# Will this change to a Trainium2 kernel pass its check?

The kernel runs 3 model parts in a row (pythia1b, helium, granmoe) on the 8 cores of one Trainium2 chip. It is written with Tile and Bass and kept as a source tree under src/, which a build step joins into one file. The check builds it, runs it in the instruction-level simulator with the race detector on, and compares the outputs with a reference. The source before the change passes.

## The change

~~~diff
--- a/src/common/vectors.py
+++ b/src/common/vectors.py
@@ -10,6 +10,8 @@
     for row, name in ((0, "helium_g_m"), (8, "granmoe_g_a")):
         v = k.ins[name].rearrange("(r c) -> r c", c=OWN)
         count.mark(k.act.dma_start(out=k.a["rows_rms"][row : row + v.shape[0], :], in_=v))
+    for n, name in enumerate(("cos", "sin")):
+        count.mark(k.act.dma_start(out=k.a["trig_raw"][:, :, n, :], in_=k.ins["pythia1b_" + name].rearrange("(n p) e -> p n e", p=P)))
 def load_rest(k):
     count, raw = k.small["rest"], k.a["bias_raw"]
     for name, column in (("b_q", B_Q), ("b_k", B_K)):
@@ -19,7 +21,6 @@
         v = k.ins["pythia1b_" + name].rearrange("(p j) -> p j", p=P)
         count.mark(k.sp.dma_start(out=raw[:, column : column + width], in_=v))
     for n, name in enumerate(("cos", "sin")):
-        count.mark(k.sp.dma_start(out=k.a["trig_raw"][:, :, n, :], in_=k.ins["pythia1b_" + name].rearrange("(n p) e -> p n e", p=P)))
         count.mark(k.sp.dma_start(out=k.a["g_trig"][:, n, :], in_=k.ins["granmoe_" + name].broadcast_to([P, 32])))
     own = k.ins["pythia1b_x"][:, bass.ds(k.sp.partition_id() * OWN, OWN)].rearrange("(n p) d -> p n d", p=96)
     count.mark(k.sp.dma_start(out=k.a["x_own"], in_=own))
--- a/src/pythia1b/prompt.py
+++ b/src/pythia1b/prompt.py
@@ -13,7 +13,8 @@
     warm(k, 40)
     norm.emit(k)
     vectors.spread_gains(k)
-    warm(k, 18)
+    rope.tables(k)
+    warm(k, 8)
 def projections(k):
     filled = {}
     for n in spread.ROW_ORDER:
@@ -41,7 +42,6 @@
     filled = {}
     up(0)
     up(1)
-    rope.tables(k)
     swapped = [rope.swap(k, name, bank, made[0]) for name, bank, made in (("q_t", 2, k.q_made), ("k_t", 3, k.k_made))]
     for name, bank, mark in (("q_t", 2, swapped[0]), ("k_t", 3, swapped[1])):
         k.turned.append(rope.turn(k, name, bank, mark))
--- a/src/pythia1b/rope.py
+++ b/src/pythia1b/rope.py
@@ -2,9 +2,9 @@
 from src.common.shapes import P, T
 from src.pythia1b.config import ROWS
 def tables(k):
-    k.bank(0)
-    k.hold(k.pe, k.small["rest"].now())
-    out = k.a.bf16(0, 64, 2, T)
+    k.bank(5)
+    k.hold(k.pe, k.small["gains"].now())
+    out = k.a.bf16(5, 64, 2, T)
     for n in range(ROWS):
         for which in range(2):
             for half in range(2):
@@ -12,7 +12,7 @@
                 last = k.pe.transpose(cols, k.a["trig_raw"][:, n, which, :], k.a["ident"])
     k.hold(k.act, k.done("pe", last))
     k.tables_made = k.done("act", k.act.copy(k.a["rope_tab"], out))
-    k.release(0, k.tables_made)
+    k.release(5, k.tables_made)
 def swap(k, name, bank, ready):
     k.bank(bank)
     k.hold(k.pe, ready)
~~~

## Review

The diff moves the trig_raw loads from the sp queue under the rest count to the act queue under the gains count, and moves rope.tables from bank 0 to bank 5, earlier. The first question is what src/common/vectors.py sets around that hunk: which count each load marks and who waits on gains.

~~~text
$ cat -n src/common/vectors.py | sed -n '1,70p'
1	from concourse import bass
2	from src.common.kit import ALU
3	from src.common.shapes import OWN, P
4	from src.pythia1b.plan import B_DOWN, B_K, B_O, B_OUT, B_Q, B_UP, B_V
5	def load_gains(k):
6	    count = k.small["gains"]
7	    for n, name in enumerate(("g_a", "b_a", "g_m", "b_m")):
8	        v = k.ins["pythia1b_" + name].rearrange("(r c) -> r c", c=1024)
9	        count.mark(k.act.dma_start(out=k.a["rows_ln"][2 * n : 2 * n + 2, :], in_=v))
10	    for row, name in ((0, "helium_g_m"), (8, "granmoe_g_a")):
11	        v = k.ins[name].rearrange("(r c) -> r c", c=OWN)
12	        count.mark(k.act.dma_start(out=k.a["rows_rms"][row : row + v.shape[0], :], in_=v))
13	def load_rest(k):
14	    count, raw = k.small["rest"], k.a["bias_raw"]
15	    for name, column in (("b_q", B_Q), ("b_k", B_K)):
16	        v = k.ins["pythia1b_" + name].rearrange("(t p) -> p t", p=P)
17	        count.mark(k.sp.dma_start(out=raw[:, column : column + 2], in_=v, allow_slow_non_contiguous=True))
18	    for name, column, width in (("b_v", B_V, 2), ("b_up", B_UP, 8), ("b_o", B_O, 2), ("b_down", B_DOWN, 2)):
19	        v = k.ins["pythia1b_" + name].rearrange("(p j) -> p j", p=P)
20	        count.mark(k.sp.dma_start(out=raw[:, column : column + width], in_=v))
21	    for n, name in enumerate(("cos", "sin")):
22	        count.mark(k.sp.dma_start(out=k.a["trig_raw"][:, :, n, :], in_=k.ins["pythia1b_" + name].rearrange("(n p) e -> p n e", p=P)))
23	        count.mark(k.sp.dma_start(out=k.a["g_trig"][:, n, :], in_=k.ins["granmoe_" + name].broadcast_to([P, 32])))
24	    own = k.ins["pythia1b_x"][:, bass.ds(k.sp.partition_id() * OWN, OWN)].rearrange("(n p) d -> p n d", p=96)
25	    count.mark(k.sp.dma_start(out=k.a["x_own"], in_=own))
26	def spread_gains(k):
27	    k.bank(3)
28	    k.hold(k.pe, k.small["gains"].now())
29	    out, column = k.a.bf16(3, P, 88), 0
30	    for name, rows, lanes in (("rows_ln", 8, 8), ("rows_rms", 12, 2)):
31	        source = k.a[name].rearrange("r (q j) -> r j q", j=lanes)
32	        for j in range(lanes):
33	            first = column + rows * j
34	            last = k.pe.transpose(out[:, first : first + rows], source[:, j, :], k.a["ident"][:rows, :rows])
35	        column += rows * lanes
36	    k.hold(k.act, k.done("pe", last))
37	    for first, width, lanes in ((0, 64, 8), (64, 24, 2)):
38	        sorted_in = k.a["gains"][:, first : first + width].rearrange("p (r j) -> p j r", j=lanes)
39	        last = k.act.copy(sorted_in, out[:, first : first + width].rearrange("p (j r) -> p j r", j=lanes))
40	    k.gains_made = k.done("act", last)
41	    k.release(3, k.gains_made)
42	def widen_biases(k):
43	    raw, wide = k.a["bias_raw"], k.a["bias"]
44	    k.hold(k.pool, k.small["rest"].now())
45	    k.settle("pool", k.pool.tensor_copy(wide[:, :B_OUT], raw[:, :B_OUT]))
46	    total = k.pool.tensor_tensor(wide[:, B_OUT:], wide[:, B_O:B_DOWN], wide[:, B_DOWN:B_OUT], ALU.add)
47	    k.biases_made = k.done("pool", total)
~~~

The lines show spread_gains holds pe on gains.now() at line 28, and load_gains runs on act while load_rest runs on sp. What does src/pythia1b/prompt.py, the second file in the diff, put before and after rope.tables in its new and old places, and which calls touch banks 5 and 0?

~~~text
$ cat -n src/pythia1b/prompt.py | sed -n '1,80p'
1	from src.common import vectors
2	from src.common.shapes import P
3	from src.granmoe import prepare
4	from src.pythia1b import attend, mlp, norm, project, rope, spread
5	UP_BANKS = (6, 7, 0, 2, 3, 4, 7, 0)
6	def warm(k, count, bank=0):
7	    for _ in range(count):
8	        k.pe.matmul(k.a.f32(bank, P, P), k.a["ident"], k.a["ones"], start=True, stop=True)
9	def front(k):
10	    k.h_a_ready, k.h_m_ready, k.hid_ready, k.turned = [None] * 16, [None] * 16, {}, []
11	    vectors.widen_biases(k)
12	    k.act.preload_act_table_set("natural_log_exp_and_others")
13	    warm(k, 40)
14	    norm.emit(k)
15	    vectors.spread_gains(k)
16	    warm(k, 18)
17	def projections(k):
18	    filled = {}
19	    for n in spread.ROW_ORDER:
20	        for pair in range(2):
21	            filled[pair] = spread.transpose(k, n, pair)
22	        warm(k, 4)
23	    for pair in range(8):
24	        spread.evacuate(k, pair, filled[pair])
25	        for d in (2 * pair, 2 * pair + 1):
26	            project.values(k, d)
27	            if d == 15:
28	                k.v_filled = k.done("pe", k.v_last)
29	            last = project.channels(k, "w_q", d, project.Q_BANK)
30	            if d == 15:
31	                k.q_filled = k.done("pe", last)
32	            last = project.channels(k, "w_k", d, project.K_BANK)
33	        if pair < 6:
34	            for n in spread.ROW_ORDER:
35	                filled[pair + 2] = spread.transpose(k, n, pair + 2)
36	    k.k_filled = k.done("pe", last)
37	    project.evacuate(k)
38	def attention_and_up(k):
39	    def up(f):
40	        filled[f] = mlp.up(k, f, 1, UP_BANKS[f])
41	    filled = {}
42	    up(0)
43	    up(1)
44	    rope.tables(k)
45	    swapped = [rope.swap(k, name, bank, made[0]) for name, bank, made in (("q_t", 2, k.q_made), ("k_t", 3, k.k_made))]
46	    for name, bank, mark in (("q_t", 2, swapped[0]), ("k_t", 3, swapped[1])):
47	        k.turned.append(rope.turn(k, name, bank, mark))
48	    up(2)
49	    up(3)
50	    banks = (4, 5, 1)
51	    scored = [attend.scores(k, n, banks[n]) for n in range(3)]
52	    powers = [attend.softmax(k, n, banks[n], scored[n]) for n in range(3)]
53	    divided = [attend.divide(k, n, powers[n]) for n in range(3)]
54	    k.act.preload_act_table_set("gelu_apprx_tanh_and_others")
55	    k.softmax_done = divided[-1]
56	    up(4)
57	    up(5)
58	    for f in range(6):
59	        mlp.gelu(k, f, 1, UP_BANKS[f], filled[f])
60	    copied = [attend.transpose(k, m, (5, 1, 6)[m], divided[-1]) for m in range(3)]
61	    up(6)
62	    up(7)
63	    for e in range(2):
64	        attend.mix(k, e, 2 + e, copied[-1])
65	    for f in (6, 7):
66	        mlp.gelu(k, f, 1, UP_BANKS[f], filled[f])
67	def down_second_half(k):
68	    steps = prepare.fold_weights(k)
69	    for d in range(16):
70	        bank = 4 + d % 4
71	        mlp.keep_part(k, d, "send_b", bank, mlp.down(k, d, 1, bank))
72	        if d > 1:
73	            for _ in range(1 + d % 2):
74	                next(steps, None)
75	    k.parts_b = (k.now("act"), k.now("dve"))
~~~

The new place is after spread_gains (line 15) and ahead of projections; warm matmuls in prompt.py use bank 0, and banks 4 and 5 serve attention later. How does src/common/kit.py, imported in vectors.py, define bank, hold, done, release and the count objects behind k.small?

~~~text
$ cat -n src/common/kit.py | sed -n '1,80p'
1	from concourse import mybir
2	from src.common.order import ENGINES, Bank, Count, Section, hold
3	from src.common.stream import Stream
4	ALU = mybir.AluOpType
5	ACT = mybir.ActivationFunctionType
6	class Kit:
7	    def __init__(self, tc, arena, ins, outs):
8	        self.tc, self.nc, self.a, self.ins, self.outs = tc, tc.nc, arena, ins, outs
9	        self.pe, self.act, self.dve = tc.nc.tensor, tc.nc.scalar, tc.nc.vector
10	        self.pool, self.sp = tc.nc.gpsimd, tc.nc.sync
11	        self.counts = {name: Count(self, "count_" + name) for name in ENGINES}
12	        self.banks = [Bank(b) for b in range(8)]
13	        self.section, self.seen = None, {}
14	        self.stream = Stream(self)
15	        self.small = {name: Count(self, "small_" + name, step=16) for name in ("gains", "rest")}
16	        self.loaded, self.ports = {}, {}
17	    def all_counts(self):
18	        return [*self.counts.values(), *self.stream.slots, *self.small.values()]
19	    def open(self, name, ends=("pe", "act", "dve")):
20	        return Section(self, name, ends)
21	    def hold(self, engine, *marks):
22	        hold(self, engine, marks)
23	    def done(self, engine, inst):
24	        return self.counts[engine].mark(inst)
25	    def settle(self, engine, inst):
26	        mark = self.done(engine, inst)
27	        self.hold(getattr(self, engine), mark)
28	        return mark
29	    def now(self, engine):
30	        return self.counts[engine].now()
31	    def bank(self, number):
32	        self.hold(self.pe, *self.banks[number].free)
33	        self.banks[number].free = ()
34	    def release(self, number, *marks):
35	        self.banks[number].free += marks
~~~

Lines 31 to 35 of kit.py show that bank waits on the marks released for that bank and then empties them; lines 2, 21 and 22 show that hold goes through src/common/order.py. In src/pythia1b/rope.py from the diff, which engine reads rope_tab and by which mark does it wait on tables_made?

~~~text
$ cat -n src/pythia1b/rope.py | sed -n '1,50p'
1	from src.common.kit import ALU
2	from src.common.shapes import P, T
3	from src.pythia1b.config import ROWS
4	def tables(k):
5	    k.bank(0)
6	    k.hold(k.pe, k.small["rest"].now())
7	    out = k.a.bf16(0, 64, 2, T)
8	    for n in range(ROWS):
9	        for which in range(2):
10	            for half in range(2):
11	                cols = out[32 * half : 32 * half + 32, which, n * P : (n + 1) * P]
12	                last = k.pe.transpose(cols, k.a["trig_raw"][:, n, which, :], k.a["ident"])
13	    k.hold(k.act, k.done("pe", last))
14	    k.tables_made = k.done("act", k.act.copy(k.a["rope_tab"], out))
15	    k.release(0, k.tables_made)
16	def swap(k, name, bank, ready):
17	    k.bank(bank)
18	    k.hold(k.pe, ready)
19	    return k.done("pe", k.pe.matmul(k.a.f32(bank, 64, T), k.a["turn"], k.a[name][0:64, 0, :], start=True, stop=True))
20	def turn(k, name, bank, swapped):
21	    tab, tmp, v = k.a["rope_tab"], k.a["rope_tmp"], k.a[name][0:64, 0, :]
22	    k.hold(k.dve, swapped, k.tables_made, k.now("dve"))
23	    k.dve.tensor_tensor(tmp[:, 0, :], v, tab[:, 0, :], ALU.mult)
24	    read = k.done("dve", k.dve.tensor_tensor(tmp[:, 1, :], k.a.f32(bank, 64, T), tab[:, 1, :], ALU.mult))
25	    k.release(bank, read)
26	    k.hold(k.dve, read)
27	    return k.done("dve", k.dve.tensor_tensor(v, tmp[:, 0, :], tmp[:, 1, :], ALU.add))
~~~

The bank rule in kit.py lines 31 to 35 and the names in the diff set what must be traced. Across the whole of src/, where are trig_raw, rope_tab, rows_ln, ident, tables_made, small counts and the load calls placed, used or waited on?

~~~text
$ grep -rnE 'trig_raw|rope_tab|rows_ln|tables_made|small\[|load_gains|load_rest|g_trig|rows_rms|"ident"|bias_raw' src
src/schedule.py:36:    vectors.load_gains(k)
src/schedule.py:43:    vectors.load_rest(k)
src/common/consts.py:9:    ("ident", "const", 1856, (P, P), BF16, "front", "final"),
src/common/consts.py:20:    k.settle("pool", pool.memset(a["ident"], 0.0))
src/common/consts.py:21:    diagonal(k, a["ident"], 0, 1.0)
src/common/vectors.py:5:def load_gains(k):
src/common/vectors.py:6:    count = k.small["gains"]
src/common/vectors.py:9:        count.mark(k.act.dma_start(out=k.a["rows_ln"][2 * n : 2 * n + 2, :], in_=v))
src/common/vectors.py:12:        count.mark(k.act.dma_start(out=k.a["rows_rms"][row : row + v.shape[0], :], in_=v))
src/common/vectors.py:13:def load_rest(k):
src/common/vectors.py:14:    count, raw = k.small["rest"], k.a["bias_raw"]
src/common/vectors.py:22:        count.mark(k.sp.dma_start(out=k.a["trig_raw"][:, :, n, :], in_=k.ins["pythia1b_" + name].rearrange("(n p) e -> p n e", p=P)))
src/common/vectors.py:23:        count.mark(k.sp.dma_start(out=k.a["g_trig"][:, n, :], in_=k.ins["granmoe_" + name].broadcast_to([P, 32])))
src/common/vectors.py:28:    k.hold(k.pe, k.small["gains"].now())
src/common/vectors.py:30:    for name, rows, lanes in (("rows_ln", 8, 8), ("rows_rms", 12, 2)):
src/common/vectors.py:34:            last = k.pe.transpose(out[:, first : first + rows], source[:, j, :], k.a["ident"][:rows, :rows])
src/common/vectors.py:43:    raw, wide = k.a["bias_raw"], k.a["bias"]
src/common/vectors.py:44:    k.hold(k.pool, k.small["rest"].now())
src/common/fold.py:4:        last = k.pe.matmul(out, k.a["ident"], recv[:, r, :], start=False, stop=r == CORES - 1, skip_group_check=True)
src/common/fold.py:12:            last = k.pe.transpose(out[:, n, j, :], k.a[own][:, j, n * 96 : (n + 1) * 96], k.a["ident"])
src/pythia1b/spread.py:15:        last = k.pe.transpose(out[:, d % 2, n * P : (n + 1) * P], x[:, d // LANES, d % LANES, :], k.a["ident"])
src/pythia1b/rope.py:6:    k.hold(k.pe, k.small["rest"].now())
src/pythia1b/rope.py:12:                last = k.pe.transpose(cols, k.a["trig_raw"][:, n, which, :], k.a["ident"])
src/pythia1b/rope.py:14:    k.tables_made = k.done("act", k.act.copy(k.a["rope_tab"], out))
src/pythia1b/rope.py:15:    k.release(0, k.tables_made)
src/pythia1b/rope.py:21:    tab, tmp, v = k.a["rope_tab"], k.a["rope_tmp"], k.a[name][0:64, 0, :]
src/pythia1b/rope.py:22:    k.hold(k.dve, swapped, k.tables_made, k.now("dve"))
src/pythia1b/plan.py:21:    ("rope_tab", "act", 16896, (64, 2, T), BF16, "front", "attend"),
src/pythia1b/plan.py:37:    ("rows_ln", "const", 4096, (8, 1024), BF16, "front", "front"),
src/pythia1b/plan.py:38:    ("rows_rms", "const", 6144, (12, OWN), BF16, "front", "front"),
src/pythia1b/plan.py:39:    ("bias_raw", "const", 864, (P, 20), BF16, "front", "final"),
src/pythia1b/plan.py:47:    ("trig_raw", "const", 1472, (P, 3, 2, 32), BF16, "front", "front"),
src/pythia1b/prompt.py:8:        k.pe.matmul(k.a.f32(bank, P, P), k.a["ident"], k.a["ones"], start=True, stop=True)
src/pythia1b/finish.py:8:    k.hold(k.pe, k.small["rest"].now())
src/pythia1b/finish.py:14:            last = k.pe.matmul(tokens, x, k.a["ident"][:96, :96], start=j == n == 0, stop=j == n == 1, skip_group_check=True)
src/pythia1b/attend.py:13:    return k.done("pe", k.pe.matmul(out[:, n * P : keys], k.a["ident"], k.a["causal"], start=False, stop=True))
src/pythia1b/attend.py:35:        last = k.pe.transpose(out[:, n * P : (n + 1) * P], k.a["probs"][:, n, m * P : (m + 1) * P], k.a["ident"])
src/granmoe/project.py:15:    k.pe.matmul(out.rearrange("p (i j t) -> p i j t", i=4, j=2), k.a["ident"], tiles, start=True, stop=False)
src/granmoe/project.py:18:        last = k.pe.matmul(out, k.a["ident"], k.a["recv_x"][:, r, :], start=False, stop=r == CORES - 1)
src/granmoe/plan.py:19:    ("g_trig", "const", 3264, (P, 2, 32), BF16, "front", "final"),
(46 lines in all)
~~~

The grep shows rope_tab at act offset 16896 in src/pythia1b/plan.py line 21, trig_raw at const offset 1472 in line 47, and turn holding dve on tables_made at rope.py line 22. Which other tiles of plan.py lie over the bytes of rope_tab in region act, and during which sections?

~~~text
$ cat -n src/pythia1b/plan.py | sed -n '1,65p'
1	from src.common.arena import BF16, F32
2	from src.common.shapes import HALF, OWN, P, T, TILES
3	BUFFERS = [
4	    ("x", "w1", 0, (P, 3, 2048), BF16, "front", "front"),
5	    ("w_v", "w1", 12288, (P, 2, 2048), BF16, "front", "qk"),
6	    ("w_q", "w1", 20480, (P, 2, 2048), BF16, "front", "qk"),
7	    ("w_k", "w1", 28672, (P, 2, 2048), BF16, "front", "qk"),
8	    ("h_a", "w1", 36864, (P, TILES, T), BF16, "front", "qk"),
9	    ("h_m", "w1", 49152, (P, TILES, T), BF16, "front", "up"),
10	    ("w_up", "w2", 0, (P, 2, 8192), BF16, "front", "up"),
11	    ("w_o", "w3", 0, (P, 2, 2048), BF16, "front", "down_a"),
12	    ("w_down", "w3", 8192, (P, 8, 2048), BF16, "front", "down_a"),
13	    ("hid", "act", 0, (P, 8, T), BF16, "attend", "down_a"),
14	    ("q_t", "act", 6144, (P, 2, T), BF16, "qk", "attend"),
15	    ("k_t", "act", 7680, (P, 2, T), BF16, "qk", "attend"),
16	    ("junk", "act", 12288, (P, 2048), BF16, "front", "front"),
17	    ("v_r", "act", 13824, (P, 3, OWN), BF16, "qk", "attend"),
18	    ("probs", "act", 11520, (P, 3, T), BF16, "attend", "attend"),
19	    ("probs_t", "act", 9216, (P, 3, T), BF16, "attend", "attend"),
20	    ("mix_t", "act", 15360, (P, 2, T), BF16, "attend", "down_a"),
21	    ("rope_tab", "act", 16896, (64, 2, T), BF16, "front", "attend"),
22	    ("rope_tmp", "act", 18432, (64, 2, T), F32, "qk", "attend"),
23	    ("send_b", "act", 21504, (P, TILES, HALF), BF16, "down_b", "fold"),
24	    ("recv_b", "act", 27648, (P, 8, 2 * HALF), BF16, "down_b", "fold"),
25	    ("send_a", "act", 6144, (P, TILES, HALF), BF16, "down_a", "gate_up"),
26	    ("recv_a", "act", 33792, (P, 8, 2 * HALF), BF16, "down_b", "gate_up"),
27	    ("own_b", "act", 12288, (P, 2, HALF), BF16, "fold", "hdown"),
28	    ("own_a", "act", 13440, (P, 2, HALF), BF16, "fold", "gate_up"),
29	    ("fold_tmp", "act", 20480, (P, HALF), F32, "fold", "gate_up"),
30	    ("recv_y", "act", 39936, (P, 8, 2 * HALF), BF16, "down_b", "decode"),
31	    ("piece_b", "act", 16896, (96, 2, OWN), BF16, "fold", "gate_up"),
32	    ("piece_a", "act", 17920, (96, 2, OWN), BF16, "fold", "gate_up"),
33	    ("x_own", "act", 66176, (96, 4, OWN), BF16, "front", "gate_up"),
34	    ("rows_b", "w3", 0, (96, 2, 2048), BF16, "fold", "gate_up"),
35	    ("rows_a", "w3", 8192, (96, 2, 2048), BF16, "fold", "gate_up"),
36	    ("gains", "const", 0, (P, 88), F32, "front", "final"),
37	    ("rows_ln", "const", 4096, (8, 1024), BF16, "front", "front"),
38	    ("rows_rms", "const", 6144, (12, OWN), BF16, "front", "front"),
39	    ("bias_raw", "const", 864, (P, 20), BF16, "front", "final"),
40	    ("bias", "const", 928, (P, 20), F32, "front", "final"),
41	    ("stats", "const", 1024, (P, 2, 4, 6), F32, "front", "front"),
42	    ("moments", "const", 1312, (P, 2, 2), F32, "front", "front"),
43	    ("norm_scale", "const", 1344, (P, 3), F32, "front", "front"),
44	    ("act_sums", "const", 1376, (P, 4), F32, "front", "front"),
45	    ("row_max", "const", 1408, (P, 3, 2), F32, "front", "attend"),
46	    ("row_sum", "const", 1440, (P, 3, 2), F32, "front", "attend"),
47	    ("trig_raw", "const", 1472, (P, 3, 2, 32), BF16, "front", "front"),
48	]
49	GAIN_A, BIAS_A, GAIN_M, BIAS_M, GAIN_H, GAIN_G = 0, 16, 32, 48, 64, 80
50	B_Q, B_K, B_V, B_UP, B_O, B_DOWN, B_OUT = 0, 2, 4, 6, 14, 16, 18
~~~

rope.py lines 5 to 15 show the bank and hold sequence, and schedule.py lines 36 and 43 issue the two loads. In src/schedule.py, in which order do load_gains, load_rest, front and the rest run?

~~~text
$ cat -n src/schedule.py | sed -n '1,75p'
1	from src.common import consts, exchange, store, vectors
2	from src.common.exchange import arrival
3	from src.common.fold import rows_from_tiles
4	from src.granmoe import body as g_body
5	from src.granmoe import finish as g_finish
6	from src.granmoe import load as g_load
7	from src.granmoe import prepare, project
8	from src.helium import body as h_body
9	from src.helium import load as h_load
10	from src.pythia1b import finish, load, prompt, second
11	def run(k):
12	    with k.open("constants", ends=("pool",)):
13	        consts.emit(k)
14	        prepare.constants(k)
15	    with k.open("stack") as section:
16	        layer_one(k)
17	        layer_two(k)
18	        layer_three(k)
19	        section.finish("w_o w_down", k.down_a_done)
20	        section.finish("x w_v w_q w_k h_a h_m", k.up_done)
21	        section.finish("w_gate", k.gate_up_done)
22	        store.rows_landed(k, section, "rows_b", "rows_b", arrival(k, "x"))
23	        section.finish("rows_a", k.piece_a)
24	    store.prompt_rows(k, 1, "rows_b")
25	    with k.open("rows") as section:
26	        store.rows_landed(k, section, "rows_a", "rows_a")
27	    store.prompt_rows(k, 0, "rows_a")
28	    with k.open("final"):
29	        g_finish.fold(k, 1)
30	        exchange.all_sent(k)
31	    store.decoded(k)
32	    with k.open("last") as section:
33	        store.rows_landed(k, section, "rows_h", "rows_h")
34	    store.helium_rows(k)
35	def layer_one(k):
36	    vectors.load_gains(k)
37	    k.stream.feed(load.prompt(k))
38	    projections = load.projections(k)
39	    k.stream.feed(projections[:1], k.loaded["x0"])
40	    k.stream.feed(projections[1:2], k.loaded["x1"])
41	    up = load.up(k)
42	    k.stream.feed(projections[2:] + up[:2])
43	    vectors.load_rest(k)
44	    k.stream.feed(up[2:] + load.out(k) + g_load.projections(k) + g_load.past(k, "k_past", "k_past"))
45	    prompt.front(k)
46	    prompt.projections(k)
47	    up = h_load.up_low(k) + h_load.up_high(k)
48	    k.stream.feed(h_load.gate(k) + up[:1], k.k_filled)
49	    prompt.attention_and_up(k)
50	    k.hold(k.pool, k.softmax_done)
51	    project.clear(k)
52	    prompt.down_second_half(k)
53	    exchange.scatter_parts(k, "part_b", "send_b", "recv_b", *k.parts_b)
54	    second.turn_keys(k)
55	    exchange.signal(k, "turned", k.keys_read)
56	    k.stream.feed(up[1:2], arrival(k, "part_b"), exchange.sent(k, "part_b"))
57	    prepare.repeat_keys(k)
58	    k.folded_b = finish.fold(k, 1, "b", 4)
59	    exchange.gather(k, "y", exchange.flat(k.a["own_b"]), k.a["recv_y"], k.folded_b, arrival(k, "turned"))
60	    second.up_first_half(k)
61	    k.stream.feed(up[2:] + h_load.down(k), arrival(k, "y"), exchange.sent(k, "y"), k.up_done)
62	    second.down_first_half(k)
63	    k.stream.feed(g_load.past(k, "v_past", "v_stage") + g_load.output(k), k.down_a_done)
64	    exchange.scatter_parts(k, "part_a", "send_a", "recv_a", *k.parts_a)
65	def layer_two(k):
66	    h_body.gate_and_up(k)
67	    exchange.to_root(k, [exchange.rows_job(k, "rows_b", "piece_b", "rows_b", k.piece_b, arrival(k, "part_a"))])
68	    exchange.signal(k, "gated", k.gate_up_done)
69	    h_body.down_first(k)
70	    exchange.gather(k, "x", k.a["send_x"], k.a["recv_x"], k.shared, k.parts_cleared)
71	    h_body.down_lane(k, 0)
72	    exchange.scatter_lane(k, "part_h0", "send_h", 0, "recv_h0", *k.parts_h, arrival(k, "gated"))
73	    k.values_made = [prepare.sort_values(k, engine, lane) for engine, lane in (("dve", 0), ("dve", 1), ("act", 2))]
74	    h_body.down_lane(k, 1)
75	    k.values_made.append(prepare.sort_values(k, "act", 3))
~~~

plan.py shows junk at act 12288 with 2048 BF16 columns, so it ends at 16384, below rope_tab at 16896; schedule.py lines 36 to 49 run load_gains first, then front, projections and attention_and_up. prompt.py lines 26 to 37 call project next, so how does src/pythia1b/project.py acquire its banks and does bank 5 belong to it?

~~~text
$ cat -n src/pythia1b/project.py | sed -n '1,60p'
1	from src.common.kit import ACT, ALU
2	from src.common.shapes import OWN, P, T, TILES, by_tile
3	from src.pythia1b.config import LANES, ROWS
4	from src.pythia1b.plan import B_K, B_Q
5	Q_BANK, K_BANK = 2, 4
6	def values(k, d):
7	    w = by_tile(k.a["w_v"], LANES)
8	    if d == 0:
9	        k.bank(0)
10	        k.bank(1)
11	    k.hold(k.pe, k.h_a_ready[d], k.loaded[f"w_v{d // 8}"])
12	    pair, single = k.a.f32(0, P, 2, OWN), k.a.f32(1, P, OWN)
13	    for n in range(ROWS):
14	        out = pair[:, n, :] if n < 2 else single
15	        k.v_last = k.pe.matmul(out, k.a["h_a"][:, d, n * P : (n + 1) * P], w[:, d, :], start=d == 0 and n != 1, stop=d == TILES - 1, skip_group_check=True)
16	def channels(k, name, d, bank):
17	    w = by_tile(k.a[name], LANES)
18	    k.hold(k.pe, k.loaded[f"{name}{d // 8}"])
19	    for e in range(2):
20	        if d == 0:
21	            k.bank(bank + e)
22	        last = k.pe.matmul(k.a.f32(bank + e, P, T), w[:, d, e * P : (e + 1) * P], k.a["h_a"][:, d, :], start=d == 0, stop=d == TILES - 1)
23	    return last
24	def evacuate(k):
25	    k.q_made, k.k_made = [None] * 2, [None] * 2
26	    k.hold(k.act, k.q_filled, k.biases_made)
27	    k.hold(k.dve, k.k_filled, k.biases_made)
28	    for e in range(2):
29	        bias = k.a["bias"][:, B_Q + e : B_Q + e + 1]
30	        k.q_made[e] = k.done("act", k.act.activation(k.a["q_t"][:, e, :], k.a.f32(Q_BANK + e, P, T), ACT.Identity, bias=bias, scale=1.0))
31	        k.release(Q_BANK + e, k.q_made[e])
32	        bias = k.a["bias"][:, B_K + e : B_K + e + 1]
33	        k.k_made[e] = k.done("dve", k.dve.tensor_scalar(k.a["k_t"][:, e, :], k.a.f32(K_BANK + e, P, T), bias, None, ALU.add))
34	        k.release(K_BANK + e, k.k_made[e])
35	    k.hold(k.act, k.v_filled)
36	    k.act.copy(k.a["v_r"][:, 0:2, :], k.a.f32(0, P, 2, OWN))
37	    k.v_ready = k.done("act", k.act.copy(k.a["v_r"][:, 2, :], k.a.f32(1, P, OWN)))
38	    k.release(0, k.v_ready)
39	    k.release(1, k.v_ready)
~~~

kit.py line 2 imports Bank, Count, Section and hold from src/common/order.py, and finish.py line 8 is the remaining pe wait on rest that the grep showed. In order.py, how does hold skip waits already seen, how does now() of a count rise, and what does Section order at its ends?

~~~text
$ cat -n src/common/order.py | sed -n '1,80p'
1	from typing import NamedTuple
2	ENGINES = ("pe", "act", "dve", "pool", "sp")
3	class Mark(NamedTuple):
4	    sem: object
5	    value: int
6	    section: str | None
7	class Count:
8	    def __init__(self, k, name, step=1):
9	        self.k, self.sem, self.step, self.value = k, k.tc.alloc_semaphore(name), step, 0
10	    def mark(self, inst):
11	        inst.then_inc(self.sem, self.step)
12	        self.value += self.step
13	        return self.now()
14	    def now(self):
15	        return Mark(self.sem, self.value, self.k.section.name)
16	class Bank:
17	    def __init__(self, number):
18	        self.number, self.free = number, ()
19	class Section:
20	    def __init__(self, k, name, ends):
21	        self.k, self.name, self.ends, self.finished = k, name, ends, {}
22	    def finish(self, names, *marks):
23	        for name in names.split():
24	            self.finished[name] = marks
25	    def __enter__(self):
26	        k = self.k
27	        assert k.section is None
28	        k.section, k.seen = self, {}
29	        for count in k.all_counts():
30	            count.value = 0
31	        for bank in k.banks:
32	            bank.free = ()
33	        k.a.touched.clear()
34	        k.loaded.clear()
35	        self.done = {}
36	        k.tc.no_sync_barrier()
37	        self.critical = k.tc.tile_critical(name=self.name, done=self.done)
38	        self.critical.__enter__()
39	        return self
40	    def __exit__(self, kind, value, trace):
41	        k = self.k
42	        if kind is None:
43	            self.list_done()
44	        k.section = None
45	        stop = self.critical.__exit__(kind, value, trace)
46	        if kind is None:
47	            k.tc.no_sync_barrier()
48	        return stop
49	    def list_done(self):
50	        k = self.k
51	        ends = [k.counts[name].now() for name in self.ends if k.counts[name].value]
52	        lists = {(m.sem, m.value): [] for marks in self.finished.values() for m in marks}
53	        free = {f"bank{b.number}": b.free for b in k.banks}
54	        for name in sorted(k.a.touched):
55	            marks = self.finished.get(name) or free.get(name) or ends
56	            for mark in marks:
57	                assert mark.section == self.name, f"{name}: finished at a mark of section {mark.section}"
58	                lists.setdefault((mark.sem, mark.value), []).append(k.a.whole(name))
59	        for c in k.all_counts():
60	            if c.value:
61	                lists.setdefault((c.sem, c.value), [])
62	        self.done.update(lists)
63	def hold(k, engine, marks):
64	    for mark in marks:
65	        if mark is None:
66	            continue
67	        assert mark.section in (None, k.section.name), f"a mark of section {mark.section} is waited for in {k.section.name}"
68	        key = (id(engine), id(mark.sem))
69	        if k.seen.get(key, 0) < mark.value:
70	            engine.wait_ge(mark.sem, mark.value)
71	            k.seen[key] = mark.value
~~~

project.py lines 19 to 34 take bank 5 through k.bank(K_BANK + e) at d 0 and release it; order.py lines 63 to 71 skip a mark that is None, and a mark whose value is no more than the one k.seen keeps for that engine and semaphore (0 if none). Open hazards: bank 5 in spread, rope_tab's bytes in other plans, lost rest and v_ready waits. Which banks does src/pythia1b/spread.py take, with k.bank, just after tables?

~~~text
$ cat -n src/pythia1b/spread.py | sed -n '1,60p'
1	from src.common.kit import ACT, ALU
2	from src.common.shapes import P, T
3	from src.pythia1b.config import LANES
4	from src.pythia1b.plan import BIAS_A, BIAS_M, GAIN_A, GAIN_M
5	ROW_ORDER = (0, 2, 1)
6	def bank_of(pair):
7	    return 6 + pair % 2
8	def transpose(k, n, pair):
9	    k.hold(k.pe, k.normed[n])
10	    if n == ROW_ORDER[0]:
11	        k.bank(bank_of(pair))
12	    out = k.a.bf16(bank_of(pair), P, 2, T)
13	    x = k.a["x"][:, n, :].rearrange("p (i q j) -> p i j q", i=2, j=LANES)
14	    for d in (2 * pair, 2 * pair + 1):
15	        last = k.pe.transpose(out[:, d % 2, n * P : (n + 1) * P], x[:, d // LANES, d % LANES, :], k.a["ident"])
16	    return k.done("pe", last)
17	def evacuate(k, pair, filled):
18	    out, g = k.a.bf16(bank_of(pair), P, 2, T), k.a["gains"]
19	    k.hold(k.dve, filled, k.gains_made)
20	    for d in (2 * pair, 2 * pair + 1):
21	        gain, bias = g[:, GAIN_A + d : GAIN_A + d + 1], g[:, BIAS_A + d : BIAS_A + d + 1]
22	        k.h_a_ready[d] = k.done("dve", k.dve.tensor_scalar(k.a["h_a"][:, d, :], out[:, d % 2, :], gain, bias, ALU.mult, ALU.add))
23	    k.hold(k.act, k.h_a_ready[2 * pair + 1])
24	    for d in (2 * pair, 2 * pair + 1):
25	        gain, bias = g[:, GAIN_M + d : GAIN_M + d + 1], g[:, BIAS_M + d : BIAS_M + d + 1]
26	        k.h_m_ready[d] = k.done("act", k.act.activation(k.a["h_m"][:, d, :], out[:, d % 2, :], ACT.Identity, bias=bias, scale=gain))
27	    k.release(bank_of(pair), k.h_m_ready[2 * pair + 1])
~~~

spread.py lines 6 to 11 use banks 6 and 7 alone for transpose, so bank 5 is clear of them. plan.py does not show other plans. Across src/, which tiles placed in act or at const 1000 to 1999 are alive in front, which code names trig tiles, and which sites call k.bank?

~~~text
$ grep -rnE 'trig|"act", [0-9]+.*"front"|"const", 1[0-9]{3},|k\.bank\(' src
src/common/consts.py:9:    ("ident", "const", 1856, (P, P), BF16, "front", "final"),
src/common/vectors.py:22:        count.mark(k.sp.dma_start(out=k.a["trig_raw"][:, :, n, :], in_=k.ins["pythia1b_" + name].rearrange("(n p) e -> p n e", p=P)))
src/common/vectors.py:23:        count.mark(k.sp.dma_start(out=k.a["g_trig"][:, n, :], in_=k.ins["granmoe_" + name].broadcast_to([P, 32])))
src/common/vectors.py:27:    k.bank(3)
src/common/fold.py:7:    k.bank(bank)
src/pythia1b/spread.py:11:        k.bank(bank_of(pair))
src/pythia1b/mlp.py:9:    k.bank(bank)
src/pythia1b/mlp.py:24:    k.bank(bank)
src/pythia1b/project.py:9:        k.bank(0)
src/pythia1b/project.py:10:        k.bank(1)
src/pythia1b/project.py:21:            k.bank(bank + e)
src/pythia1b/rope.py:5:    k.bank(0)
src/pythia1b/rope.py:12:                last = k.pe.transpose(cols, k.a["trig_raw"][:, n, which, :], k.a["ident"])
src/pythia1b/rope.py:17:    k.bank(bank)
src/pythia1b/plan.py:16:    ("junk", "act", 12288, (P, 2048), BF16, "front", "front"),
src/pythia1b/plan.py:21:    ("rope_tab", "act", 16896, (64, 2, T), BF16, "front", "attend"),
src/pythia1b/plan.py:33:    ("x_own", "act", 66176, (96, 4, OWN), BF16, "front", "gate_up"),
src/pythia1b/plan.py:41:    ("stats", "const", 1024, (P, 2, 4, 6), F32, "front", "front"),
src/pythia1b/plan.py:42:    ("moments", "const", 1312, (P, 2, 2), F32, "front", "front"),
src/pythia1b/plan.py:43:    ("norm_scale", "const", 1344, (P, 3), F32, "front", "front"),
src/pythia1b/plan.py:44:    ("act_sums", "const", 1376, (P, 4), F32, "front", "front"),
src/pythia1b/plan.py:45:    ("row_max", "const", 1408, (P, 3, 2), F32, "front", "attend"),
src/pythia1b/plan.py:46:    ("row_sum", "const", 1440, (P, 3, 2), F32, "front", "attend"),
src/pythia1b/plan.py:47:    ("trig_raw", "const", 1472, (P, 3, 2, 32), BF16, "front", "front"),
src/pythia1b/finish.py:7:    k.bank(bank)
src/pythia1b/attend.py:8:    k.bank(bank)
src/pythia1b/attend.py:31:    k.bank(bank)
src/pythia1b/attend.py:41:    k.bank(bank)
src/granmoe/project.py:12:    k.bank(bank)
src/granmoe/project.py:26:    k.bank(bank)
src/granmoe/project.py:38:    k.bank(bank)
src/granmoe/plan.py:6:    ("k_past", "act", 36864, (ROWS, SEQS, LANES * HEAD), BF16, "front", "up"),
src/granmoe/plan.py:9:    ("g_wq", "act", 49152, (P, TILES, 2 * HEAD), BF16, "front", "attend"),
src/granmoe/plan.py:10:    ("g_wk", "act", 51200, (P, TILES, HEAD), BF16, "front", "attend"),
src/granmoe/plan.py:11:    ("g_wv", "act", 52224, (P, TILES, HEAD), BF16, "front", "attend"),
src/granmoe/plan.py:12:    ("f_tmp", "act", 53248, (P, 2, TILES * HEAD), F32, "front", "attend"),
src/granmoe/plan.py:15:    ("f_q", "act", 57984, (P, TILES, 2, 2 * HEAD), BF16, "front", "decode"),
src/granmoe/plan.py:16:    ("f_k", "act", 62080, (P, TILES, 2 * HEAD), BF16, "front", "decode"),
src/granmoe/plan.py:17:    ("f_v", "act", 64128, (P, TILES, 2 * HEAD), BF16, "front", "decode"),
src/granmoe/plan.py:19:    ("g_trig", "const", 3264, (P, 2, 32), BF16, "front", "final"),
(53 lines in all)
~~~

The grep, cut at 40 of 53 lines, showed k.bank sites in mlp.py and attend.py but none in norm.py, and granmoe tiles at act 36864 or above; helium lines are unseen. For closing bytes and PSUM: what are T and ROWS, which code names junk and v_ready, and which PSUM views do norm, mlp and attend take?

~~~text
$ grep -rnE 'a\.(f32|bf16)\(([05]|bank),|"act", (1[0-9]{4}|[0-9]{1,4}), .*"front"|v_ready|"junk"\]|^(P|T|OWN|ROWS)\b.*=' src
src/common/fold.py:9:    out = k.a.bf16(bank, 96, 2, 2, P)
src/common/shapes.py:1:P = 128
src/common/shapes.py:4:T = 384
src/common/shapes.py:8:OWN = 256
src/pythia1b/norm.py:17:    mean_on_act(k, sums, x[:, 1, :], k.a["junk"])
src/pythia1b/norm.py:18:    squared = squares_on_act(k, sums, x[:, 1, :], k.a["junk"])
src/pythia1b/config.py:7:ROWS = 3
src/pythia1b/mlp.py:10:    out = k.a.f32(bank, P, HALF)
src/pythia1b/mlp.py:18:    out, bias = k.a.f32(bank, P, HALF), k.a["bias"][:, B_UP + f : B_UP + f + 1]
src/pythia1b/mlp.py:25:    out = k.a.f32(bank, P, HALF)
src/pythia1b/mlp.py:35:    out = k.a.f32(bank, P, HALF)
src/pythia1b/project.py:12:    pair, single = k.a.f32(0, P, 2, OWN), k.a.f32(1, P, OWN)
src/pythia1b/project.py:36:    k.act.copy(k.a["v_r"][:, 0:2, :], k.a.f32(0, P, 2, OWN))
src/pythia1b/project.py:37:    k.v_ready = k.done("act", k.act.copy(k.a["v_r"][:, 2, :], k.a.f32(1, P, OWN)))
src/pythia1b/project.py:38:    k.release(0, k.v_ready)
src/pythia1b/project.py:39:    k.release(1, k.v_ready)
src/pythia1b/rope.py:7:    out = k.a.bf16(0, 64, 2, T)
src/pythia1b/rope.py:19:    return k.done("pe", k.pe.matmul(k.a.f32(bank, 64, T), k.a["turn"], k.a[name][0:64, 0, :], start=True, stop=True))
src/pythia1b/rope.py:24:    read = k.done("dve", k.dve.tensor_tensor(tmp[:, 1, :], k.a.f32(bank, 64, T), tab[:, 1, :], ALU.mult))
src/pythia1b/plan.py:16:    ("junk", "act", 12288, (P, 2048), BF16, "front", "front"),
src/pythia1b/plan.py:21:    ("rope_tab", "act", 16896, (64, 2, T), BF16, "front", "attend"),
src/pythia1b/prompt.py:8:        k.pe.matmul(k.a.f32(bank, P, P), k.a["ident"], k.a["ones"], start=True, stop=True)
src/pythia1b/finish.py:9:    out = k.a.f32(bank, P, 2, HALF)
src/pythia1b/finish.py:26:    out = k.a.f32(bank, P, 2, HALF)[:, j, :]
src/pythia1b/attend.py:10:    out = k.a.f32(bank, P, T)[:, :keys]
src/pythia1b/attend.py:16:    s = k.a.f32(bank, P, T)[:, :keys]
src/pythia1b/attend.py:33:    out = k.a.bf16(bank, P, T)
src/pythia1b/attend.py:42:    k.hold(k.pe, k.v_ready, copied)
src/pythia1b/attend.py:43:    out = k.a.f32(bank, P, T)
src/granmoe/config.py:5:ROWS = 80
src/granmoe/project.py:13:    out = k.a.f32(bank, P, TILES * SEQS)
src/granmoe/project.py:28:    out = k.a.f32(bank, P, SEQS)
src/granmoe/project.py:40:    out = k.a.f32(bank, P, 4, SEQS)
src/granmoe/project.py:46:    out, mask = k.a.f32(bank, P, 4, SEQS), k.a["g_mask"]
src/granmoe/finish.py:8:    out = k.a.bf16(bank, P, 2, 128)
src/granmoe/finish.py:18:    out = k.a.f32(bank, P, 256)
src/granmoe/prepare.py:17:    out = k.a.bf16(bank, P, GROUP, LANES, ROWS)
src/granmoe/prepare.py:30:    k.keys_made = k.done("dve", k.dve.tensor_copy(pairs, k.a.bf16(bank, P, GROUP, PAST)))
src/granmoe/attend.py:10:    out = k.a.f32(bank, P, LANES, 48)
src/granmoe/attend.py:20:    out, top, diff = k.a.f32(bank, P, LANES, 48), k.a["g_top"], k.a["g_diff"]
(47 lines in all)
~~~

That grep gives T 384 and pythia ROWS 3, junk used by norm.py lines 17 and 18, mix holding pe on v_ready at attend.py line 42, and fixed views of banks 0 and 1 in project, none of bank 5; its last lines were cut. Does the changed kernel run clean, given that g_trig's readers and helium's tiles stayed unread?

## Verdict

1. The change loads trig_raw on act under gains and builds rope_tab in bank 5 before projections. 2. Lost rest wait: load_gains runs whole before front (schedule.py 36, 45), so gains.now() (order.py 14) includes both trig loads. The remaining rest loads keep pool's wait (vectors.py 44); act and dve wait on biases_made (project.py 26-27), and finish.py 8 holds pe itself. The readers of g_trig were not read: open, likely covered by that chain. 3. Bank 5: tables releases it with tables_made; project.py 21 takes bank 4 + e, so kit.py 32 makes pe wait for the copy. spread uses 6 and 7, warm in prompt.py 0. This weighs most and is closed. 4. rope_tab bytes: junk ends at 12288 + 2048*2 = 16384, v_r at 13824 + 3*256*2 = 15360, mix_t at 15360 + 2*384*2 = 16896; rope_tab ends at 16896 + 2*384*2 = 18432, where rope_tmp starts. trig_raw ends at 1472 + 3*2*32*2 = 1856, where ident starts. Helium's plan was not read: open, but rope_tab is declared from front. 5. Lost late mark: turn waits on swapped, and pe waited for q_made through bank 2 and ready (rope.py 17-18). mix holds v_ready (attend.py 42), and bank 0 is released by it. 6. Deadlock: gains loads are issued on act ahead of its wait; up to the end of tables, pe waits on nothing later than these. Outcome: passes.

Forecast: passes.

## The check

~~~text
tile_stack_pythia1b_helium_granmoe.py: 41 modules, 1434 lines
Relative error of output 0 in the simulator: 4.123e-03
Relative error of output 1 in the simulator: 4.886e-03
Relative error of output 2 in the simulator: 4.886e-03
1 passed
~~~

## What the pass rests on

The check answered that the changed kernel passes, with errors up to 4.886e-03; it does not say why. project.py line 21 waits through bank 5's free marks on the act copy. In src/pythia1b/norm.py, which marks become k.normed, and can one of them, held by pe in spread.py line 9, order that copy another way?

~~~text
$ cat -n src/pythia1b/norm.py | sed -n '1,70p'
1	from src.common.kit import ALU
2	from src.common.norms import inverse_root, mean_on_act, row_moments, squares_on_act
3	COLUMNS = 2048
4	def scale(k, n, mean, op, *marks):
5	    x, root = k.a["x"][:, n, :], k.a["norm_scale"][:, n : n + 1]
6	    k.hold(k.dve, *marks)
7	    return k.done("dve", k.dve.tensor_scalar(x, x, mean, root, op, ALU.mult))
8	def emit(k):
9	    x, stats, moments, sums = k.a["x"], k.a["stats"], k.a["moments"], k.a["act_sums"]
10	    roots, eps = k.a["norm_scale"], k.a["eps_ln"]
11	    k.hold(k.dve, k.loaded["x0"])
12	    first = row_moments(k, stats[:, 0, :, :], moments[:, 0, :], x[:, 0, :])
13	    k.hold(k.act, first)
14	    root0 = inverse_root(k, roots[:, 0:1], moments[:, 0, 1:2], 1, eps)
15	    normed0 = scale(k, 0, moments[:, 0, 0:1], ALU.subtract, root0)
16	    k.hold(k.act, k.loaded["x1"])
17	    mean_on_act(k, sums, x[:, 1, :], k.a["junk"])
18	    squared = squares_on_act(k, sums, x[:, 1, :], k.a["junk"])
19	    k.hold(k.dve, k.loaded["x2"])
20	    third = row_moments(k, stats[:, 1, :, :], moments[:, 1, :], x[:, 2, :])
21	    k.hold(k.act, third)
22	    root2 = inverse_root(k, roots[:, 2:3], moments[:, 1, 1:2], 1, eps)
23	    k.hold(k.act, squared)
24	    root1 = inverse_root(k, roots[:, 1:2], sums[:, 2:3], COLUMNS, eps)
25	    normed2 = scale(k, 2, moments[:, 1, 0:1], ALU.subtract, root2)
26	    normed1 = scale(k, 1, sums[:, 1:2], ALU.add, root1)
27	    k.normed = (normed0, normed1, normed2)
~~~

norm.py lines 15, 25 and 26 make the three normed marks on dve, and line 27 gathers them; they come from act roots that precede spread_gains and tables in front, so they do not order the later copy. For the forecast without line 15's release: where does lib/concourse state how its race detector orders a PSUM read against a later write?

~~~text
$ grep -rnE 'RaceCondition|race_detect|detect_race|vector clock|happens.before' lib/concourse
(library or docs, not printed)
~~~

The grep pointed to lib/concourse/race_detector.pyi lines 2, 41 to 54 and 141 but did not itself give the ordering rule for a PSUM read and a later write. What do lines 1 to 70 of that file say about bank conflicts?

~~~text
$ cat -n lib/concourse/race_detector.pyi | sed -n '1,70p'
(library or docs, not printed)
~~~

race_detector.pyi lines 41 to 49 showed the bank rule: when two engines use the same PSUM bank in the same 32-partition quadrant and no order holds between them, that is a PsumBankConflict, a subclass of RaceCondition; reads count too, and the bytes need not overlap. In the passing kernel, tables' release of bank 5 appears to carry that order; does dropping just that release make the check report a race?

k.release(5, k.tables_made) in src/pythia1b/rope.py guards bank 5 between act's copy of the tables and the K projection. It puts tables_made in the free marks, and k.bank(4 + 1) at d 0 in src/pythia1b/project.py makes pe wait on it. Without it, that bank call finds no mark; normed and h_a_ready come from dve, and gains_made precedes the copy on act. The first w_k matmul into bank 5 should then be unordered with act's read, and the race detector should refuse it.

~~~diff
--- a/src/pythia1b/rope.py
+++ b/src/pythia1b/rope.py
@@ -12,7 +12,6 @@
                 last = k.pe.transpose(cols, k.a["trig_raw"][:, n, which, :], k.a["ident"])
     k.hold(k.act, k.done("pe", last))
     k.tables_made = k.done("act", k.act.copy(k.a["rope_tab"], out))
-    k.release(5, k.tables_made)
 def swap(k, name, bank, ready):
     k.bank(bank)
     k.hold(k.pe, ready)
~~~

Likely a data race in the run: the race detector should raise PsumBankConflict or RaceCondition on PSUM bank 5, between act's copy into rope_tab and the first K projection matmul on pe.

~~~text
tile_stack_pythia1b_helium_granmoe.py: 41 modules, 1433 lines
E   concourse.bass_interp.WorkerRaceCondition: Worker process crashed during simulation: 1 (exit code 1), 2 (exit code 1), 3 (exit code 1), 4 (exit code 1), 5 (exit code 1), 6 (exit code 1), 7 (exit code 1), 8 (exit code 1)
E   Worker 1 raised bass_rust.PsumBankConflict: PSUM bank conflict (core 0): PE WRITE(bank5) and the earlier Activation READ(bank5) both use PSUM bank 5, partitions 0-31, and nothing orders them: the earlier instruction is Activation instruction #20 and engine PE is only synchronized with Activation instructions through #19. Two engines may not access one 2048-byte PSUM bank within the same 32-partition quadrant at the same time, reads included and whether or not their bytes overlap (here partitions 0-63 on Activation and 0-127 on PE): the bank is one single-ported RAM per partition and the hardware does not arbitrate. On trn2 the NEFF runs to completion and NRT reports TRAINIUM_NC_ERROR_TYPE_PSUM_COLLISION (NRT_EXEC_COMPLETED_WITH_ERR, code 1004), a colliding read can return corrupted data and a colliding Activation or DVE write is mostly dropped; measured for every pairing of a PE write, an Activation read or write and a DVE read or write in one block, clean across quadrants and across banks. Order the two with a semaphore wait, or put them on different banks. (neuron-cc's schedule
E   Prior Instruction I-336 : ACT TensorCopy wait:S[count_pe]>=2 out=[dt.bfloat16@timed_kernel/rope_tab_335_set:[[768, 64], [1, 768]]] in=[dt.bfloat16@bank5_set:[[1024, 64], [1, 768]]]  update:S[count_act]++1 layer=timed_kernel
E   Current Instruction I-392 :  PE Matmult out=[dt.float32@bank5_set:[[512, 128], [1, 384]]] in=[dt.bfloat16@timed_kernel/h_a_374_set:[[6144, 128], [1, 384]], dt.bfloat16@timed_kernel/w_k_164_set+128:[[4096, 128], [1, 128]]] start_tensor_calc=True stop_tensor_calc=False tile_size=(128, 128) tile_position=(0, 0)  layer=timed_kernel
E   Prior READ AP: PhysicalAccessPattern(ap=[[1024, 64], [1, 768]], offset=0, dtype=dt.bfloat16, dynamic_ap_info=None, memref='bank5', memsetref='bank5_set', shape_register=None, bass_ap=None)
E   Current WRITE AP: PhysicalAccessPattern(ap=[[512, 128], [1, 384]], offset=0, dtype=dt.float32, dynamic_ap_info=None, memref='bank5', memsetref='bank5_set', shape_register=None, bass_ap=None)
E   Prior Instruction Traceback:
E     File "test_sim_stack_pythia1b_helium_granmoe.py", line 1161, in test_tile_stack_pythia1b_helium_granmoe
E       _rtest()
E     File "test_sim_stack_pythia1b_helium_granmoe.py", line 867, in test_tile_stack_pythia1b_helium_granmoe
E       _ret = tile_stack_pythia1b_helium_granmoe_kernel(tc, ins, outs)
E     File "src/main.py:24, in tile_stack_pythia1b_helium_granmoe_kernel
E       schedule__run(k)
E     File "src/schedule.py:16, in schedule__run
E       schedule__layer_one(k)
E     File "src/schedule.py:45, in schedule__layer_one
E       pythia1b_prompt__front(k)
E     File "src/pythia1b/prompt.py:16, in pythia1b_prompt__front
E       pythia1b_rope__tables(k)
E     File "src/pythia1b/rope.py:14, in pythia1b_rope__tables
E       k.tables_made = k.done("act", k.act.copy(k.a["rope_tab"], out))
E   Current Instruction Traceback:
E     File "test_sim_stack_pythia1b_helium_granmoe.py", line 1161, in test_tile_stack_pythia1b_helium_granmoe
E       _rtest()
E     File "test_sim_stack_pythia1b_helium_granmoe.py", line 867, in test_tile_stack_pythia1b_helium_granmoe
E       _ret = tile_stack_pythia1b_helium_granmoe_kernel(tc, ins, outs)
E     File "src/main.py:24, in tile_stack_pythia1b_helium_granmoe_kernel
E       schedule__run(k)
E     File "src/schedule.py:16, in schedule__run
E       schedule__layer_one(k)
E     File "src/schedule.py:46, in schedule__layer_one
E       pythia1b_prompt__projections(k)
E     File "src/pythia1b/prompt.py:33, in pythia1b_prompt__projections
E       last = pythia1b_project__channels(k, "w_k", d, pythia1b_project__K_BANK)
E     File "src/pythia1b/project.py:22, in pythia1b_project__channels
E       last = k.pe.matmul(k.a.f32(bank + e, common_shapes__P, common_shapes__T), w[:, d, e * common_shapes__P : (e + 1) * common_shapes__P], k.a["h_a"][:, d, :], start=d == 0, stop=d == common_shapes__TILES - 1)
E   (The other workers' errors are in this exception's `raised`, and on stderr.)
1 failed
~~~

## Why

In src/pythia1b/rope.py, tables has act copy bank 5 into rope_tab and then releases the bank with tables_made. In src/pythia1b/project.py, k.bank(bank + e) at d 0 makes pe wait for that mark before the first w_k matmul into bank 5. With the release removed, the run ended in PsumBankConflict on bank 5: pe was synchronized with act through instruction #19, while the copy was #20. The trig_raw loads are marked on gains before spread_gains holds pe on gains.now(); the passing run agrees, but no run isolates this or the dropped wait on rest.

In these runs, reuse of the bank that tables fills held where the mark of act's copy was released into it and the next k.bank on it made pe wait, and failed where that release was removed.

Read before the verdict: src/common/vectors.py:1-70, src/pythia1b/prompt.py:1-80, src/common/kit.py:1-80, src/pythia1b/rope.py:1-50, src/pythia1b/plan.py:1-65, src/schedule.py:1-75, src/pythia1b/project.py:1-60, src/common/order.py:1-80, src/pythia1b/spread.py:1-60.
